# Will this change to a Trainium2 kernel pass its check?

The kernel runs 3 model parts in a row (granite350, mixerl, yuan) on the 8 cores of one Trainium2 chip. It is written with Tile and Bass and kept as a source tree under src/, which a build step joins into one file. The check builds it, runs it in the instruction-level simulator with the race detector on, and compares the outputs with a reference. The source before the change passes.

## The change

~~~diff
--- a/src/common/exchange.py
+++ b/src/common/exchange.py
@@ -22,7 +22,7 @@
             rank = core % 8
             if rank:
                 peer = get_cc_xor_peer_info(core, rank)
-                self.cc.remote_dma(out[:, rank, :], src, remote_sem=sem, pid=peer.peer_pid, routing_id=peer.peer_routing_id, dma_engine_mask=peer.peer_dma_mask)
+                self.cc.remote_dma(out[:, rank - 1, :], src, remote_sem=sem, pid=peer.peer_pid, routing_id=peer.peer_routing_id, dma_engine_mask=peer.peer_dma_mask)
             else:
                 masks = [get_cc_xor_peer_info(core + r, r).peer_dma_mask for r in range(1, 8)]
                 self.cc.wait_inc(sem, sum(bin(m).count("1") for m in masks), acquire=[out])
--- a/src/granite350/attention.py
+++ b/src/granite350/attention.py
@@ -18,34 +18,33 @@
         scores.unit(S, nc, k, 0, t)
     S.pe.wait(*st.ready[1][0])
     scores.rows(S, nc, k, 0)
-    nothing = [lambda: None]
+    nothing = lambda: None
     for kv in range(4):
-        units = [lambda t=t: scores.unit(S, nc, k, kv + 1, t) for t in scores.ORDER]
-        if kv == 0:
-            between = nothing + units + [lambda: (scores.rows(S, nc, k, 1), project(S, nc, k))]
-        elif kv == 1:
-            between = [lambda: turn(S, nc, k)] + units + [lambda: scores.rows(S, nc, k, 2)]
-        elif kv == 2:
-            between = units + nothing + [lambda: scores.rows(S, nc, k, 3)]
-        else:
-            between = nothing + [lambda: flip(S, nc, k, 0)] + 4 * nothing
+        u = [lambda t=t: scores.unit(S, nc, k, kv + 1, t) for t in scores.ORDER]
+        rows = lambda: scores.rows(S, nc, k, kv + 1)
+        between = [
+            [nothing, lambda: project(S, nc, k), u[0], u[1], lambda: (u[2](), u[3]()), rows],
+            [lambda: turn(S, nc, k), u[0], u[1], u[2], u[3], rows],
+            [u[0], u[1], u[2], u[3], rows, nothing],
+            [nothing, lambda: flip(S, nc, k, 0), nothing, nothing, nothing, nothing],
+        ][kv]
         probs.head(S, nc, k, kv, between)
     nc.scalar.preload_act_table(ACT.Silu)
     S.leave(S.pe, m.hT, k.stream.tiles["w_q1"], m.kall, m.kT, m.qT, m.mrow, m.vx, m.qr, m.mixN, c.ident, c.mask, c.maskT, c.zeros, *m.p)
-    S.leave(S.act, m.kT, m.qT, *m.p)
-    S.leave(S.dve, m.kT, m.qT, m.mrow, m.mixN, m.mixT, m.small, m.rope_a, m.rope_b, k.cos, k.sin)
-    S.leave(S.pool, m.qr, m.rope_a, m.rope_b)
+    S.leave(S.act, m.kT, m.qT, m.q2, m.small, *m.p)
+    S.leave(S.dve, m.kT, m.qT, m.mrow, m.mixN, m.mixT, m.small)
+    S.leave(S.pool, m.qr, m.q2, m.rope_a, m.rope_b, k.cos, k.sin)
 def project(S, nc, k):
     st = k.attn
-    S.pe.wait(S.dve, st.max_done[6])
-    st.rotated = query.second(S, nc, k, 1)
-    st.bank1 = S.dve.n
+    S.pe.wait(S.dve, st.max_done[3])
+    st.bank3, st.rotated = query.second(S, nc, k, 3)
+    st.ready[1].append(st.bank3)
 def turn(S, nc, k):
     st = k.attn
     S.pe.wait(S.dve, st.max_done[7])
     marks = keys.turn(S, nc, k, 1, 0)
     marks += [query.turn(S, nc, k, kv, kv, st.rotated) for kv in (2, 3)]
-    st.ready[2] = st.ready[3] = [*marks, (S.dve, st.bank1)]
+    st.ready[2] = st.ready[3] = marks
 def flip(S, nc, k, kp):
     m, c, st = k.g, k.consts, k.attn
     S.pe.wait(S.dve, st.max_done[15])
--- a/src/granite350/plan.py
+++ b/src/granite350/plan.py
@@ -32,8 +32,9 @@
         hid=[at("mixN", f"hid{i}", [128, 512], at=1024 * i) for i in range(2)],
         junk=at("qT", "junk", [128, 1024]),
         part=at("part", "part", [128, 1024]),
-        xr=ar.place("g_xr", [128, 1026], BF, RECV + 36352),
-        got=ar.place("g_got", [128, 1024], BF, RECV + 36352 + 2080),
+        q2=at("xo", "q2", [128, 512], F32),
+        xr=ar.place("g_xr", [128, 1026], BF, RECV + 36928),
+        got=ar.place("g_got", [128, 1024], BF, RECV + 36928 + 2080),
         kall=ar.place("g_kall", [128, 8, 256], BF, RECV),
         vall=ar.place("g_vall", [128, 8, 256], BF, RECV + 4096),
     )
--- a/src/granite350/query.py
+++ b/src/granite350/query.py
@@ -1,6 +1,6 @@
 from src.common import transpose, warm
 from src.common.matmul import accumulate
-from src.common.types import BF
+from src.common.types import ACT, ALU, BF
 from src.granite350 import rope
 def first(S, nc, k):
     m, ar = k.g, k.arena
@@ -14,9 +14,15 @@
     S.leave(S.dve, m.rope_a, m.rope_b, m.qr, m.qT, m.small, k.cos, k.sin, ar.pairs[0], ar.pairs[3])
     S.leave(S.act, m.qT, ar.pairs[3])
 def second(S, nc, k, bank):
-    S.dve.wait(S.pe, project(S, nc, k, 1, bank))
-    S.pool.wait(S.dve, S.dve.mark(products(nc, k, 1, bank)))
-    return S.pool, S.pool.mark(combine(nc.gpsimd, k, 1))
+    m = k.g
+    S.act.wait(S.pe, project(S, nc, k, 1, bank))
+    emptied = S.act.mark(nc.scalar.activation(m.q2[:], k.arena.bank(bank), ACT.Copy, scale=k.r1))
+    S.pool.wait(S.act, emptied)
+    q, half = m.q2[:].rearrange("p (h e) -> p h e", e=32), slice(512, 1024)
+    for out, table in ((m.rope_a, k.cos), (m.rope_b, k.sin)):
+        last = nc.gpsimd.tensor_tensor(out[:, half].rearrange("p (h e) -> p h e", e=32), q, table[:].unsqueeze(1).broadcast_to((128, 16, 32)), op=ALU.mult)
+    S.pool.settle(last)
+    return (S.act, emptied), (S.pool, S.pool.mark(combine(nc.gpsimd, k, 1)))
 def project(S, nc, k, n, bank):
     wq = k.stream.tiles[f"w_q{n}"]
     return accumulate(S, nc, k.arena.bank(bank), [(k.g.hT[:, i, :], wq[:, i, :]) for i in range(8)])
--- a/src/mixerl/channels.py
+++ b/src/mixerl/channels.py
@@ -1,18 +1,18 @@
 from src.common import norms, transpose
 from src.common.matmul import accumulate
-from src.common.types import ACT, BF
+from src.common.types import ACT, BF, F32
 from src.mixerl import config as C
 NORM_BANKS = (4, 5, 0)
 def norm(S, nc, k, tiles):
     m, c, ar = k.m, k.consts, k.arena
     stats = {j: m.small[:, 16 * j : 16 * j + 16] for j in tiles}
-    power = {}
     for j in tiles:
-        S.pool.wait(S.dve, norms.mean_var(S, nc, m.x2full[:, :, j, :], stats[j]))
-        power[j] = norms.rsqrt(S, nc, stats[j][:, 13:14], stats[j][:, 13:14], 1.0, C.EPS, c.half[:])
+        last = nc.vector.bn_aggr(stats[j][:, 12:14], m.x2full[:, :, 384 + 12 * j : 396 + 12 * j].bitcast(F32))
+    S.pool.wait(S.dve, S.dve.mark(last))
+    var = m.small[:, 16 * tiles[0] : 16 * tiles[-1] + 16].rearrange("p (j s) -> p j s", s=16)[:, :, 13]
+    S.dve.wait(S.pool, norms.rsqrt(S, nc, var, var, 1.0, C.EPS, c.half[:].broadcast_to((128, len(tiles)))))
     for j in tiles:
-        S.dve.wait(S.pool, power[j])
-        h = S.dve.mark(norms.apply(nc, m.hj[j][:].rearrange("p (c f) -> p c f", c=8), m.x2full[:, :, j, :], stats[j]))
+        h = S.dve.mark(norms.apply(nc, m.hj[j][:].rearrange("p (c f) -> p c f", c=8), m.x2full[:, :, 128 * j : 128 * j + 128], stats[j]))
         S.pe.wait(S.dve, h)
         out = ar.bank(NORM_BANKS[j]).bitcast(BF)
         cols = m.hj[j][:].rearrange("p (q i) -> p i q", i=8)
--- a/src/mixerl/plan.py
+++ b/src/mixerl/plan.py
@@ -11,7 +11,7 @@
         hj=[at("kT", f"hj{i}", [128, 1024], at=2048 * i) for i in range(3)],
         hT=at("qT", "hT", [128, 8, 384], wide=True),
         gc=at("vx", "gc", [128, 4, 384]),
-        x2b=at("vx", "x2b", [128, 3, 128], at=3072),
+        x2b=at("vx", "x2b", [128, 420], at=3072),
         part=[at("rope_a", "part0", [128, 8, 2, 128]), at("hT", "part1", [128, 8, 1, 128])],
         gt=at("mixT", "gt", [128, 4, 128]),
         x2=at("part", "x2", [128, 3, 128], F32),
@@ -20,16 +20,20 @@
         b_up=at("small2", "b_up", [128, 4], F32, 256),
         xt=recv(8192, "xt", [128, 3, 128]),
         ht=recv(8960, "ht", [128, 3, 128]),
-        x2full=recv(9728, "x2full", [128, 8, 3, 128]),
-        got=[recv(15872, "got0", [128, 8, 2, 128]), recv(19968, "got1", [128, 8, 1, 128])],
-        y1=[recv(22016, "y1a", [128, 8, 2, 128]), recv(26112, "y1b", [128, 8, 1, 128])],
+        x2full=recv(9728, "x2full", [128, 8, 420]),
+        got=[recv(16448, "got0", [128, 8, 2, 128]), recv(20544, "got1", [128, 8, 1, 128])],
+        y1=[recv(22592, "y1a", [128, 8, 2, 128]), recv(26688, "y1b", [128, 8, 1, 128])],
     )
-def loads(stream, w):
+def loads(stream, w, *names):
     tok = [
         (w["w_tu0"].rearrange("(k p) n -> p k n", p=128), lambda t: t[:, 0:1536].rearrange("p (k n) -> p k n", k=3)),
         (w["w_td0"].rearrange("(k p) n -> p k n", p=128), lambda t: t[:, 1536:3072].rearrange("p (k n) -> p k n", k=4)),
     ]
-    stream.add("m_tok", [128, 3072], tok)
-    stream.add("m_up", [128, 8, 512], [(w["w_c0up"].rearrange("(p k) n -> p k n", p=128), lambda t: t[:])])
-    stream.add("m_down", [128, 4, 1024], [(w["w_c0down"].rearrange("(k p) n -> p k n", p=128), lambda t: t[:])])
+    every = {
+        "m_tok": ([128, 3072], tok),
+        "m_up": ([128, 8, 512], [(w["w_c0up"].rearrange("(p k) n -> p k n", p=128), lambda t: t[:])]),
+        "m_down": ([128, 4, 1024], [(w["w_c0down"].rearrange("(k p) n -> p k n", p=128), lambda t: t[:])]),
+    }
+    for name in names:
+        stream.add(name, *every[name])
 
--- a/src/mixerl/tokens.py
+++ b/src/mixerl/tokens.py
@@ -1,4 +1,4 @@
-from src.common.types import ACT, ALU
+from src.common.types import ACT, ALU, F32
 def run(S, nc, k):
     m, ar = k.m, k.arena
     for vec, op in ((k.g_t, ALU.mult), (k.b_t, ALU.add)):
@@ -22,7 +22,10 @@
                 done.append(S.pe.mark(last))
     for j in range(3):
         S.dve.wait(S.pe, done[j])
-        last = nc.vector.scalar_tensor_tensor(m.x2b[:, j, :], ar.bank(4 + j)[:, 0:128], k.b_td[:, j : j + 1], m.xt[:, j, :], op0=ALU.add, op1=ALU.add)
+        last = nc.vector.scalar_tensor_tensor(m.x2b[:, 128 * j : 128 * j + 128], ar.bank(4 + j)[:, 0:128], k.b_td[:, j : j + 1], m.xt[:, j, :], op0=ALU.add, op1=ALU.add)
+    S.dve.settle(last)
+    for j in range(3):
+        last = nc.vector.bn_stats(m.x2b[:, 384 + 12 * j : 396 + 12 * j].bitcast(F32), m.x2b[:, 128 * j : 128 * j + 128])
     S.dve.mark(last)
     S.leave(S.dve, m.x2b)
     for j in range(3):
--- a/src/schedule.py
+++ b/src/schedule.py
@@ -7,7 +7,7 @@
 from src.common.section import Beats
 from src.common.stream import Stream
 from src.common import warm
-from src.common.types import BF
+from src.common.types import BF, I32
 from src.granite350 import attention, front, mixout, mlp, query
 from src.granite350 import config as granite_config
 from src.granite350 import plan as granite_plan
@@ -41,8 +41,10 @@
     k.stream = Stream(ar, tc)
     granite_plan.loads(k.stream, k.w)
     yuan_plan.loads_in(k.stream, yw, range(0, 2))
-    mixer_plan.loads(k.stream, mw)
-    yuan_plan.loads_in(k.stream, yw, range(2, 8))
+    mixer_plan.loads(k.stream, mw, "m_tok", "m_up")
+    yuan_plan.loads_in(k.stream, yw, range(2, 6))
+    mixer_plan.loads(k.stream, mw, "m_down")
+    yuan_plan.loads_in(k.stream, yw, range(6, 8))
     yuan_plan.loads_down(k.stream, yw)
     k.beats = Beats(tc)
     k.sems = {n: tc.alloc_semaphore(f"in_{n}") for n in ("x", "cos", "sin", "gains", "late", "rows", *k.rows)}
@@ -72,14 +74,13 @@
             mixout.run(S, nc, k)
             mlp.own(S, nc, k)
         ex.pair(g.xr[:], g.xo[:])
-        k.stream.batch("y_in3", behind=(g.xr,), sent=(g.xo,))
+        k.stream.batch("y_in5", behind=(g.xr,), sent=(g.xo,))
         with k.beats.section("granite_other") as S:
             mlp.carry(k)
             S.act.wait(S.dve, c.turn_rows(S, nc, k.arena.bank(3)))
             mlp.hidden(S, nc, k, 1, lambda: yuan_fold.run(S, nc, k, (0, 1)))
             mlp.down(S, nc, k, lambda: yuan_fold.run(S, nc, k, (2, 3)))
         ex.pair(g.got[:], g.part[:])
-        k.stream.batch("y_in7")
         with k.beats.section("granite_rest") as S:
             mlp.rest(S, nc, k)
         with k.beats.section("granite_output") as S:
@@ -95,8 +96,8 @@
         fold(k, 4, 5)
         with k.beats.section("mixer_tokens") as S:
             tokens.run(S, nc, k)
-        ex.send(m.x2full[:].rearrange("p c j f -> p c (j f)"), m.x2b[:].rearrange("p j f -> p (j f)"), repeat="R p f -> S p R f")
-        fold(k, 5, 7)
+        ex.send(m.x2full[:].bitcast(I32), m.x2b[:].bitcast(I32), repeat="R p f -> S p R f")
+        fold(k, 5, 6)
         waiting(k, 6, 60)
         k.stream.batch("y_down2", behind=(m.x2full,), sent=(m.x2b,))
         with k.beats.section("mixer_channels") as S:
@@ -104,7 +105,7 @@
         ex.send(flat(m.got[0]), flat(m.part[0], True), rearrange="R p (S f) -> S p R f")
         with k.beats.section("mixer_second_up") as S:
             channels.second_up(S, nc, k)
-        fold(k, 7, 8)
+        fold(k, 6, 8)
         waiting(k, 6, 40)
         with k.beats.section("mixer_output0") as S:
             output.run(S, nc, k, 0)
@@ -116,16 +117,17 @@
         with k.beats.section("yuan_hidden") as S:
             yuan_norm.turn(S, nc, k)
             hidden.run(S, nc, k)
+            hidden.down(S, nc, k, 0)
         ex.gather(y.y0[:], g.y0[:])
+        for t in range(2):
+            nc.sync.dma_start(out=y.res[:, t, :], in_=m.y1[0][:, bass.ds((k.pid_sp % 4) * 2, 2), t, :])
+        ex.send(y.got[0][:], y.part[0][:], rearrange="R p (S f) -> S p R f")
         with k.beats.section("mixer_output1") as S:
             output.run(S, nc, k, 1)
         ex.send(flat(m.y1[1]), m.y1o[1][:].rearrange("p j f -> p (j f)"), repeat="R p f -> S p R f")
-        for t in range(2):
-            nc.sync.dma_start(out=y.res[:, t, :], in_=m.y1[0][:, bass.ds((k.pid_sp % 4) * 2, 2), t, :])
-        for t in range(2):
-            with k.beats.section(f"yuan_down{t}") as S:
-                hidden.down(S, nc, k, t)
-            ex.send(y.got[t][:], y.part[t][:], rearrange="R p (S f) -> S p R f")
+        with k.beats.section("yuan_down1") as S:
+            hidden.down(S, nc, k, 1)
+        ex.send(y.got[1][:], y.part[1][:], rearrange="R p (S f) -> S p R f")
         for t in range(2):
             with k.beats.section(f"yuan_output{t}") as S:
                 yuan_output.run(S, nc, k, t)
@@ -150,12 +152,12 @@
     for j in range(8):
         rows = outs[0][128 * j : 128 * j + 128, :].rearrange("(c i) d -> i c d", c=8)
         nc.sync.dma_start(out=rows[:, 0, :], in_=g.y0[16 * j : 16 * j + 16, :])
-        nc.sync.dma_start(out=rows[:, 1:8, :], in_=y.y0[16 * j : 16 * j + 16, 1:8, :])
+        nc.sync.dma_start(out=rows[:, 1:8, :], in_=y.y0[16 * j : 16 * j + 16])
     for j in range(3):
         dst = outs[1][128 * j : 128 * j + 128, :].rearrange("p (c f) -> p c f", c=8)
         nc.sync.dma_start(out=dst, in_=m.y1[j // 2][:, :, j % 2, :])
     for t in range(2):
         dst = outs[2][128 * t : 128 * t + 128, :].rearrange("p (c f) -> p c f", c=8)
         nc.sync.dma_start(out=dst[:, 0, :], in_=y.out[t][:])
-        nc.sync.dma_start(out=dst[:, 1:8, :], in_=y.y2[t][:, 1:8, :])
+        nc.sync.dma_start(out=dst[:, 1:8, :], in_=y.y2[t][:])
 
--- a/src/yuan/hidden.py
+++ b/src/yuan/hidden.py
@@ -4,27 +4,32 @@
 from src.yuan import norm
 def run(S, nc, k):
     m, ar = k.y, k.arena
-    k.hid_done = []
+    k.hid_done, marks = [], []
     w = [k.stream.tiles[f"y_in{i}"] for i in range(8)]
     for mark in k.yT_ready:
         S.pe.wait(*mark)
+    def products(b):
+        a, n = C.HID[b]
+        if b >= 2:
+            S.pe.wait(S.dve, k.hid_done[b - 2])
+        outs = [ar.bank(2 * (b % 2) + q)[0:n, 0:256] for q in range(2)]
+        marks.append([accumulate(S, nc, out, [(w[i][:, q, a : a + n], m.yT[:, i, :]) for i in range(8)]) for q, out in enumerate(outs)])
+    products(0)
+    products(1)
+    norm.factors(S, nc, k)
+    S.dve.wait(S.act, k.rb_ready)
     for b, (a, n) in enumerate(C.HID):
         gate, up = (ar.bank(2 * (b % 2) + q)[0:n, 0:256] for q in range(2))
         tg, tu, sg = (x[b % 2][0:n, :] for x in (m.tg, m.tu, m.sg))
-        if b >= 2:
-            S.pe.wait(S.dve, k.hid_done[b - 2])
-        marks = [accumulate(S, nc, out, [(w[i][:, q, a : a + n], m.yT[:, i, :]) for i in range(8)]) for q, out in enumerate((gate, up))]
-        if b == 0:
-            norm.factors(S, nc, k)
-            S.dve.wait(S.act, k.rb_ready)
-        S.dve.wait(S.pe, marks[0])
-        g = S.dve.mark(nc.vector.tensor_tensor(tg, gate, m.rb[0:n, :], op=ALU.mult))
-        S.act.wait(S.dve, g)
+        S.dve.wait(S.pe, marks[b][0])
+        S.act.wait(S.dve, S.dve.mark(nc.vector.tensor_tensor(tg, gate, m.rb[0:n, :], op=ALU.mult)))
         s = S.act.mark(nc.scalar.activation(sg, tg, ACT.Silu))
-        S.dve.wait(S.pe, marks[1])
+        S.dve.wait(S.pe, marks[b][1])
         S.dve.settle(nc.vector.tensor_tensor(tu, up, m.rb[0:n, :], op=ALU.mult))
         S.dve.wait(S.act, s)
         k.hid_done.append(S.dve.mark(nc.vector.tensor_tensor(m.hid[0:n, b, :], tu, sg, op=ALU.mult)))
+        if b + 2 < len(C.HID):
+            products(b + 2)
     S.leave(S.pe, m.yT, *w, *ar.pairs[0:2])
     S.leave(S.act, *m.sg, *m.tg)
     S.leave(S.dve, m.rb, m.hid, *m.tg, *m.tu, *m.sg, *ar.pairs[0:2])
@@ -35,6 +40,8 @@
         pairs = []
         for b, (a, n) in enumerate(C.HID):
             w = k.stream.tiles[f"y_down{b // 2}"]
+            if t == 0:
+                S.pe.wait(S.dve, k.hid_done[b])
             pairs.append((m.hid[0:n, b, 128 * t : 128 * t + 128], w[0:n, b % 2, 512 * q : 512 * q + 512]))
         p = accumulate(S, nc, bank, pairs)
         line, copy = ((S.act, nc.scalar.copy), (S.dve, nc.vector.tensor_copy))[q % 2]
--- a/src/yuan/norm.py
+++ b/src/yuan/norm.py
@@ -1,5 +1,5 @@
 from src.common import norms, transpose
-from src.common.types import BF
+from src.common.types import ALU, BF
 from src.yuan import config as C
 def turn(S, nc, k):
     m, c, ar = k.y, k.consts, k.arena
@@ -13,9 +13,9 @@
         line, copy = ((S.act, nc.scalar.copy), (S.dve, nc.vector.tensor_copy))[h]
         line.wait(S.pe, p)
         k.yT_ready.append((line, line.mark(copy(m.yT[:, 4 * h : 4 * h + 4, :].rearrange("p i t -> p (i t)"), bank))))
-    for t in range(2):
-        ss = norms.square_sum(S, nc, m.junk[t][:].rearrange("p (c f) -> p c f", c=8), y1[:, :, t, :], m.small[:, t : t + 1])
-    S.pool.wait(S.act, ss)
+    rows = [(m.junk[t][:].rearrange("p (c f) -> p c f", c=8), y1[:, :, t, :], m.small[:, t : t + 1]) for t in range(2)]
+    S.pool.wait(S.act, norms.square_sum(S, nc, *rows[0]))
+    S.pool.wait(S.dve, S.dve.mark(nc.vector.tensor_tensor_reduce(rows[1][0], rows[1][1], rows[1][1], 1.0, 0.0, ALU.mult, ALU.add, rows[1][2])))
     k.r_ready = norms.rsqrt(S, nc, m.small[:, 2:4], m.small[:, 0:2], 1 / C.HALF, C.EPS, c.half[:].broadcast_to((128, 2)))
 def factors(S, nc, k):
     m, c, ar = k.y, k.consts, k.arena
@@ -29,7 +29,7 @@
     S.act.wait(S.pe, S.pe.mark(p))
     k.rb_ready = S.act.mark(nc.scalar.copy(m.rb[:], out))
     S.leave(S.pe, k.m.y1[0], m.rt, c.ident, c.ident32, *ar.pairs[2:4])
-    S.leave(S.act, k.m.y1[0], m.yT, *m.junk, m.small, m.rb, *ar.pairs[2:4])
-    S.leave(S.dve, m.yT, m.rt, m.small, ar.pairs[2])
+    S.leave(S.act, k.m.y1[0], m.yT, m.junk[0], m.small, m.rb, *ar.pairs[2:4])
+    S.leave(S.dve, k.m.y1[0], m.junk[1], m.yT, m.rt, m.small, ar.pairs[2])
     S.leave(S.pool, m.small, c.half)
 
--- a/src/yuan/plan.py
+++ b/src/yuan/plan.py
@@ -20,9 +20,9 @@
         res=at("hT", "res", [128, 2, 256]),
         out=[at("kr", "out0", [128, 256]), at("v", "out1", [128, 256])],
         small=at("small", "small", [128, 8], F32),
-        got=[recv(28160 + 4096 * i, f"got{i}", [128, 8, 256]) for i in range(2)],
-        y0=recv(36352, "y0all", [128, 8, 1024]),
-        y2=[recv(4096 * i, f"y2all{i}", [128, 8, 256]) for i in range(2)],
+        got=[recv(28736 + 4096 * i, f"got{i}", [128, 8, 256]) for i in range(2)],
+        y0=recv(36928, "y0all", [128, 7, 1024]),
+        y2=[recv(4096 * i, f"y2all{i}", [128, 7, 256]) for i in range(2)],
     )
 def loads_in(stream, w, blocks):
     for i in blocks:
~~~

## Review

The change shifts receive offsets, alters the gather slots, and reorders streams and sections. In which order do the sections, sends and batches of src/schedule.py stand before the change, up to granite_other?

~~~text
$ cat -n src/schedule.py | sed -n '1,80p'
1	from contextlib import ExitStack
2	from types import SimpleNamespace
3	import concourse.bass as bass
4	from src.common.arena import CONST, RECV, Arena, Region
5	from src.common.consts import Consts
6	from src.common.exchange import Exchange
7	from src.common.section import Beats
8	from src.common.stream import Stream
9	from src.common import warm
10	from src.common.types import BF
11	from src.granite350 import attention, front, mixout, mlp, query
12	from src.granite350 import config as granite_config
13	from src.granite350 import plan as granite_plan
14	from src.mixerl import channels, hand, output, tokens
15	from src.mixerl import fold as mixer_fold
16	from src.mixerl import plan as mixer_plan
17	from src.yuan import fold as yuan_fold
18	from src.yuan import hidden
19	from src.yuan import norm as yuan_norm
20	from src.yuan import output as yuan_output
21	from src.yuan import plan as yuan_plan
22	def setup(tc, ins, stack):
23	    nc = tc.nc
24	    k = SimpleNamespace(nc=nc)
25	    k.arena = ar = Arena(nc, stack)
26	    k.w = {n.removeprefix("granite350_"): v for n, v in ins.items() if n.startswith("granite350_")}
27	    mw = {n.removeprefix("mixerl_"): v for n, v in ins.items() if n.startswith("mixerl_")}
28	    yw = {n.removeprefix("yuan_"): v for n, v in ins.items() if n.startswith("yuan_")}
29	    k.pid_sp, k.pid_pool = nc.sync.partition_id(), nc.gpsimd.partition_id()
30	    k.g, k.m, k.y = granite_plan.tensors(ar), mixer_plan.tensors(ar), yuan_plan.tensors(ar)
31	    region = Region(ar, CONST, RECV)
32	    k.consts = c = Consts(region, granite_config.BIG)
33	    k.cos, k.sin = region("cos", [128, 32], BF, 2), region("sin", [128, 32], BF, 2)
34	    k.g_t, k.b_t, k.b_dn = (region(n, [128, 128], BF, 2) for n in ("g_t", "b_t", "b_dn"))
35	    k.b_c16 = region("b_c16", [128, 8], BF, 2)
36	    k.rows = {"g_t": (k.g_t, mw["g_t0"]), "b_t": (k.b_t, mw["b_t0"]), "b_dn": (k.b_dn, mw["b_c0down"])}
37	    k.g_a, k.g_m = (c.gain(k.w[n], granite_plan.ORDER) for n in ("g_a", "g_m"))
38	    k.g_c, k.b_c = (c.gain(mw[n], "(p k) -> p k") for n in ("g_c0", "b_c0"))
39	    k.b_tu, k.b_td, k.b_up, k.g_y = (c.turned(v) for v in (mw["b_tu0"], mw["b_td0"], mw["b_c0up"], yw["g_m"]))
40	    k.ss1, k.r1, k.ss2, k.r2 = (k.g.small[:, i : i + 1] for i in range(4))
41	    k.stream = Stream(ar, tc)
42	    granite_plan.loads(k.stream, k.w)
43	    yuan_plan.loads_in(k.stream, yw, range(0, 2))
44	    mixer_plan.loads(k.stream, mw)
45	    yuan_plan.loads_in(k.stream, yw, range(2, 8))
46	    yuan_plan.loads_down(k.stream, yw)
47	    k.beats = Beats(tc)
48	    k.sems = {n: tc.alloc_semaphore(f"in_{n}") for n in ("x", "cos", "sin", "gains", "late", "rows", *k.rows)}
49	    return k
50	def run(tc, ins, outs):
51	    nc = tc.nc
52	    with ExitStack() as stack:
53	        k = setup(tc, ins, stack)
54	        g, m, y, c = k.g, k.m, k.y, k.consts
55	        buffers = [g.kall, g.vall, g.xr, g.got, m.xt, m.ht, m.x2full, *m.got, *m.y1, *y.got, y.y0, *y.y2]
56	        stack.enter_context(tc.manual_schedule())
57	        ex = Exchange(tc, stack, buffers, 16)
58	        gains = [(eng, c.gains[i], k.sems[n], list(c.gain_loads(2 * i, 2 * i + 2))) for i, (eng, n) in enumerate(((nc.scalar, "gains"), (nc.sync, "late")))]
59	        rows = (nc.sync, c.raw, k.sems["rows"], list(c.row_loads()))
60	        own = [(nc.sync, tile, k.sems[n], [(tile[:], src[:].unsqueeze(0).broadcast_to((128, 128)))]) for n, (tile, src) in k.rows.items()]
61	        cos, sin = (front.own_rows(k, n, t) for n, t in (("cos", k.cos), ("sin", k.sin)))
62	        k.stream.batch(gains[0], front.own_rows(k, "x", g.x), "wkv", cos, sin, "w_q0")
63	        with k.beats.section("granite_front") as S:
64	            front.run(S, nc, k)
65	        ex.send(g.kall[:], g.kr[:], repeat="R (j i) f -> S (R i) j f", sizes={"i": 16})
66	        ex.send(g.vall[:], g.v[:], repeat="R (j i) f -> S (R i) j f", sizes={"i": 16})
67	        with k.beats.section("granite_query") as S:
68	            query.first(S, nc, k)
69	        k.stream.batch("w_q1", "w_o1", gains[1], rows, *own, "y_in1", behind=(g.kall, g.vall), sent=(g.kr, g.v))
70	        with k.beats.section("granite_own") as S:
71	            attention.run(S, nc, k)
72	            mixout.run(S, nc, k)
73	            mlp.own(S, nc, k)
74	        ex.pair(g.xr[:], g.xo[:])
75	        k.stream.batch("y_in3", behind=(g.xr,), sent=(g.xo,))
76	        with k.beats.section("granite_other") as S:
77	            mlp.carry(k)
78	            S.act.wait(S.dve, c.turn_rows(S, nc, k.arena.bank(3)))
79	            mlp.hidden(S, nc, k, 1, lambda: yuan_fold.run(S, nc, k, (0, 1)))
80	            mlp.down(S, nc, k, lambda: yuan_fold.run(S, nc, k, (2, 3)))
~~~

Lines 55 to 80 show the manual schedule, the Exchange with 16 as its last argument, and the batches up to granite_other. How does src/common/arena.py place named tiles, what are the sizes, and are overlays checked?

~~~text
$ cat -n src/common/arena.py | sed -n '1,41p'
1	from src.common.types import F32, U8
2	SLOT, SLOTS = 8192, 13
3	RING, CONST, RECV, WORK = 0, 106496, 110592, 163328
4	END = 212832
5	CELLS = dict(
6	    x=2048, y0=2048, hT=2048, rope_a=4096, rope_b=4096, kr=512, v=512, qr=2048, vx=4160, kT=8192, qT=4096, p=4096,
7	    mixT=2048, mixN=2048, small=512, small2=512, xs=2080, xo=2080, part=2048,
8	)
9	class Arena:
10	    def __init__(self, nc, stack):
11	        self.nc = nc
12	        self.base = -(-nc.sbuf_base // 32) * 32
13	        stack.enter_context(nc.sbuf_tensor("arena", [128, END], U8))
14	        at, self.cells = WORK, {}
15	        for name, size in CELLS.items():
16	            self.cells[name] = (at, at + size)
17	            at += size
18	        assert at <= END, at
19	        self.pairs = [nc.alloc_psum_tensor(f"pair{i}", [128, 1024], F32) for i in range(4)]
20	    def place(self, name, shape, dtype, offset):
21	        return self.nc.alloc_sbuf_tensor_at(name, list(shape), dtype, offset=self.base + offset)
22	    def cell(self, cell, name, shape, dtype, at=0, wide=False):
23	        a, b = self.cells[cell]
24	        size = 4 if dtype == F32 else 2
25	        for d in shape[1:]:
26	            size *= d
27	        assert wide or a + at + size <= b, (name, at, size)
28	        return self.place(name, shape, dtype, a + at)
29	    def bank(self, i):
30	        return self.pairs[i // 2][:, 512 * (i % 2) : 512 * (i % 2) + 512]
31	class Region:
32	    def __init__(self, arena, start, end):
33	        self.arena, self.at, self.end = arena, start, end
34	    def __call__(self, name, shape, dtype, size):
35	        n = size
36	        for d in shape[1:]:
37	            n *= d
38	        t = self.arena.place(name, shape, dtype, self.at)
39	        self.at += -(-n // 32) * 32
40	        assert self.at <= self.end, (name, self.at, self.end)
41	        return t
~~~

src/common/arena.py gives xo 2080 and vx 4160 in CELLS, and ring slots of 8192 bytes; the asserts cover the end of the work area, of a cell (unless wide) and of a region, not an overlap. x2b grows from 768 to 840 bytes (420 times 2). Who else lies in xo, vx, hT and small in src/granite350/plan.py, and what batches does it load?

~~~text
$ cat -n src/granite350/plan.py | sed -n '1,60p'
1	from types import SimpleNamespace
2	from src.common.arena import RECV
3	from src.common.types import BF, F32
4	ORDER = "(h p k) -> p h k"
5	def tensors(ar):
6	    def at(cell, name, shape, dtype=BF, at=0):
7	        return ar.cell(cell, "g_" + name, shape, dtype, at)
8	    return SimpleNamespace(
9	        x=at("x", "x", [128, 1024]),
10	        y0=at("y0", "y0", [128, 1024]),
11	        hT=at("hT", "hT", [128, 8, 128]),
12	        rope_a=at("rope_a", "rope_a", [128, 1024], F32),
13	        rope_b=at("rope_b", "rope_b", [128, 1024], F32),
14	        kr=at("kr", "kr", [128, 256]),
15	        v=at("v", "v", [128, 256]),
16	        qr=at("qr", "qr", [128, 1024]),
17	        vx=at("vx", "vx", [128, 8, 4, 65]),
18	        kT=at("kT", "kT", [128, 4, 8, 128]),
19	        qT=at("qT", "qT", [128, 4, 8, 4, 16]),
20	        p=[at("p", f"p{i}", [128, 512], at=1024 * i) for i in range(4)],
21	        mixT=at("mixT", "mixT", [128, 2, 4, 128]),
22	        mixN=at("mixN", "mixN", [128, 2, 4, 2, 64]),
23	        small=at("small", "small", [128, 64], F32),
24	        mrow=at("small", "mrow", [128, 16], at=256),
25	        junk0=at("mixT", "junk0", [128, 1024]),
26	        x1=at("rope_a", "x1", [128, 1024], F32),
27	        hidT=at("rope_b", "hidT", [128, 4, 4, 128]),
28	        x1b=at("qr", "x1b", [128, 1024]),
29	        xs=at("xs", "xs", [128, 1024]),
30	        xo=at("xo", "xo", [128, 1026]),
31	        sg=[at("p", f"sg{i}", [128, 512], F32, 2048 * i) for i in range(2)],
32	        hid=[at("mixN", f"hid{i}", [128, 512], at=1024 * i) for i in range(2)],
33	        junk=at("qT", "junk", [128, 1024]),
34	        part=at("part", "part", [128, 1024]),
35	        xr=ar.place("g_xr", [128, 1026], BF, RECV + 36352),
36	        got=ar.place("g_got", [128, 1024], BF, RECV + 36352 + 2080),
37	        kall=ar.place("g_kall", [128, 8, 256], BF, RECV),
38	        vall=ar.place("g_vall", [128, 8, 256], BF, RECV + 4096),
39	    )
40	def tile(x, t):
41	    return x.rearrange("p (h c k) -> p h k c", h=2, k=4)[:, t // 4, t % 4, :]
42	def loads(stream, w):
43	    def rows(name, h, cols=slice(0, 1024)):
44	        return w[name].rearrange("(h p k) n -> p h k n", h=2, k=4)[:, h, :, cols]
45	    kv = []
46	    for q, n in enumerate(("w_k", "w_v")):
47	        kv.append((w[n].rearrange("(h p k) n -> p h (k n)", h=2, k=4), lambda t, q=q: t[:, q].rearrange("p (h k) n -> p h (k n)", h=2)))
48	    stream.add("wkv", [128, 2, 8, 256], kv)
49	    for n in range(2):
50	        parts = [(rows("w_q", h, slice(512 * n, 512 * n + 512)), lambda t, h=h: t[:, 4 * h : 4 * h + 4, :]) for h in range(2)]
51	        stream.add(f"w_q{n}", [128, 8, 512], parts)
52	    wo = w["w_o"].rearrange("(kp kv g e) n -> kp kv e g n", kp=2, kv=2, g=4)
53	    for kp in range(2):
54	        stream.add(f"w_o{kp}", [128, 4, 1024], [(wo[kp, kv], lambda t, kv=kv: t[64 * kv : 64 * kv + 64]) for kv in range(2)])
55	    for name in ("w_gate", "w_up"):
56	        for h in range(2):
57	            stream.add(f"{name}{h}", [128, 4, 1024], [(rows(name, h), lambda t: t[:])])
58	    down = w["w_down"].rearrange("(f p k) n -> f p k n", f=2, k=4)
59	    for f in range(2):
60	        stream.add(f"w_down{f}", [128, 4, 1024], [(down[f], lambda t: t[:])])
~~~

The plan puts g_xo [128, 1026] in xo, g_xr at RECV+36352 and g_got 2080 bytes behind it, and adds eleven stream entries wkv to w_down1 before the y_in and mixer ones. How does src/common/stream.py assign its ring slots and order a batch's loads behind a receive?

~~~text
$ cat -n src/common/stream.py | sed -n '1,30p'
1	from src.common.arena import SLOT, SLOTS
2	from src.common.types import BF
3	RINGS = 16
4	class Stream:
5	    def __init__(self, arena, tc):
6	        self.tc, self.nc, self.arena, self.n, self.batches = tc, tc.nc, arena, 0, 0
7	        self.sems = [tc.alloc_semaphore(f"ring{i}") for i in range(RINGS)]
8	        self.plan, self.tiles = [], {}
9	    def add(self, name, shape, parts, slot=None):
10	        self.plan.append((name, shape, parts, len(self.plan) % SLOTS if slot is None else slot))
11	    def batch(self, *items, behind=(), sent=()):
12	        self.batches += 1
13	        done = {}
14	        with self.tc.tile_critical(name=f"stream{self.batches}", done=done):
15	            if behind:
16	                self.nc.sync.keepalive_nop([self.nc.sync.lower_ap(b[:]) for b in behind])
17	                self.nc.sync.clobber_nop([self.nc.sync.lower_ap(b[:]) for b in sent])
18	            for item in items:
19	                for eng, tile, sem, copies in self._upto(item) if isinstance(item, str) else [item]:
20	                    for out, src in copies:
21	                        eng.dma_start(out=out, in_=src).then_inc(sem, 16)
22	                    done.setdefault((sem, 16 * len(copies)), []).extend([tile[:], *(b[:] for b in (*behind, *sent))])
23	                    behind = sent = ()
24	    def _upto(self, last):
25	        name = None
26	        while name != last:
27	            name, shape, parts, slot = self.plan[self.n]
28	            tile = self.tiles[name] = self.arena.place(name, shape, BF, SLOT * slot)
29	            yield self.nc.sync, tile, self.sems[self.n % RINGS], [(part(tile), src) for src, part in parts]
30	            self.n += 1
~~~

Where add is given no slot, slots go by plan position modulo 13, and semaphores go by position modulo 16, so positions 13 to 18 now load at the y_in5 batch, likely into slots 0 to 5. Slot 5 still holds w_gate0 by the plan count. Does src/granite350/mlp.py read w_gate0 after granite_own, in hidden with half 1, and what does own release?

~~~text
$ cat -n src/granite350/mlp.py | sed -n '1,80p'
1	from src.common import transpose
2	from src.common.matmul import accumulate
3	from src.common.types import ACT, ALU, BF
4	from src.granite350 import config as C
5	from src.granite350.mixout import factors
6	def own(S, nc, k):
7	    m, ar = k.g, k.arena
8	    k.hid_ready, k.hidT_ready, k.flip_done, k.silu_done = {}, {}, {}, {}
9	    S.act.wait(S.pool, k.r2_ready)
10	    S.dve.wait(S.pool, k.r2_ready)
11	    hidden(S, nc, k, 0, ready=k.x1T_ready)
12	    S.leave(S.pe, m.xs, *[k.stream.tiles[f"{w}{h}"] for w in ("w_gate", "w_up") for h in range(2)], *ar.pairs)
13	    S.leave(S.dve, m.small, *m.hid, *m.sg, *ar.pairs)
14	    S.leave(S.act, m.small, *m.sg, *ar.pairs)
15	def carry(k):
16	    k.hid_ready = dict.fromkeys(k.hid_ready, 0)
17	    k.silu_done = dict.fromkeys(k.silu_done, 0)
18	def hidden(S, nc, k, b, fill=None, ready=(0, 0)):
19	    m = k.g
20	    rows, factor = ((m.xs, k.r2), (m.xr, factors(m.xr)))[b]
21	    for q, name in enumerate(("w_gate", "w_up")):
22	        marks = _products(S, nc, k, b, q, name, rows[:, 0:1024].rearrange("p (k t) -> p k t", k=8), ready)
23	        if b:
24	            S.leave(S.pe, *[k.stream.tiles[f"{name}{h}"] for h in range(2)])
25	        for n in range(2):
26	            (_silu, _product)[q](S, nc, k, 2 * b + n, marks[n], factor)
27	        if (b, q) == (1, 0):
28	            flip(S, nc, k, 0)
29	            flip(S, nc, k, 1)
30	            fill()
31	def _products(S, nc, k, b, q, name, rows, ready):
32	    marks = []
33	    for h in range(2):
34	        w = k.stream.tiles[f"{name}{h}"]
35	        S.pe.wait(S.dve, ready[h])
36	        for n in range(2):
37	            out = k.arena.bank(4 * b + 2 * q + n)
38	            marks.append(accumulate(S, nc, out, [(rows[:, 4 * h + i, :], w[:, i, 512 * n : 512 * n + 512]) for i in range(4)], first=h == 0, last=h == 1))
39	    return marks[2:]
40	def _silu(S, nc, k, f, mark, factor):
41	    m = k.g
42	    S.act.wait(S.pe, mark)
43	    S.act.wait(S.dve, k.hid_ready.get(f - 2, 0))
44	    bank = k.arena.bank(4 * (f // 2) + f % 2)
45	    k.silu_done[f] = S.act.mark(nc.scalar.activation(m.sg[f % 2][:], bank, ACT.Silu, scale=factor))
46	def _product(S, nc, k, f, mark, factor):
47	    m = k.g
48	    S.dve.wait(S.pe, mark)
49	    S.dve.wait(S.act, k.silu_done[f])
50	    S.dve.wait(S.pe, k.flip_done.get(f - 2, 0))
51	    bank = k.arena.bank(4 * (f // 2) + 2 + f % 2)
52	    k.hid_ready[f] = S.dve.mark(nc.vector.scalar_tensor_tensor(m.hid[f % 2][:], bank, factor, m.sg[f % 2][:], op0=ALU.mult, op1=ALU.mult))
53	def flip(S, nc, k, f):
54	    m, c = k.g, k.consts
55	    out = k.arena.bank(f).bitcast(BF)
56	    S.pe.wait(S.dve, k.hid_ready[f])
57	    S.pe.wait(S.act, k.silu_done[f])
58	    units = m.hid[f % 2][:].rearrange("p (c i) -> p i c", i=4)
59	    k.flip_done[f] = transpose.blocks(S, nc, c.ident, [out[:, 128 * i : 128 * i + 128] for i in range(4)], [units[:, i, :] for i in range(4)])
60	    line, copy = ((S.act, nc.scalar.copy), (S.dve, nc.vector.tensor_copy))[f % 2]
61	    line.wait(S.pe, k.flip_done[f])
62	    k.hidT_ready[f] = (line, line.mark(copy(m.hidT[:, f].rearrange("p k t -> p (k t)"), out[:, 0:512])))
63	def _down(S, nc, k, b, n):
64	    m = k.g
65	    for f in range(2):
66	        w = k.stream.tiles[f"w_down{f}"]
67	        S.pe.wait(*k.hidT_ready[2 * b + f])
68	        pairs = [(m.hidT[:, 2 * b + f, i, :], w[:, i, 512 * n : 512 * n + 512]) for i in range(4)]
69	        mark = accumulate(S, nc, k.arena.bank(4 + 2 * b + n), pairs, first=f == 0, last=f == 1)
70	    return mark
71	def down(S, nc, k, fill):
72	    m, ar = k.g, k.arena
73	    S.pe.wait(S.act, k.silu_done[3])
74	    own = _down(S, nc, k, 0, 0)
75	    flip(S, nc, k, 2)
76	    flip(S, nc, k, 3)
77	    fill()
78	    S.dve.wait(S.pe, own)
79	    S.dve.mark(nc.vector.scalar_tensor_tensor(m.x1[:, 0:512], ar.bank(4), C.RESIDUAL, m.x1[:, 0:512], op0=ALU.mult, op1=ALU.add))
80	    for n, line in enumerate((S.act, S.dve)):
~~~

Lines 18 to 39 of mlp.py show that hidden with b equal to 1, run in granite_other, multiplies by the tiles w_gate0 to w_up1 again. How does src/common/section.py build a section, and what becomes of its marks and left tiles?

~~~text
$ cat -n src/common/section.py | sed -n '1,38p'
1	class Line:
2	    def __init__(self, eng, sem):
3	        self.eng, self.sem, self.n, self.met = eng, sem, 0, {}
4	    def mark(self, inst):
5	        inst.then_inc(self.sem, 1)
6	        self.n += 1
7	        return self.n
8	    def settle(self, inst):
9	        self.wait(self, self.mark(inst))
10	        return self.n
11	    def wait(self, line, n):
12	        if n > self.met.get(line, 0):
13	            self.eng.wait_ge(line.sem, n)
14	            self.met[line] = n
15	class Section:
16	    def __init__(self, tc, sems, name):
17	        self.tc, self.name, self.done = tc, name, {}
18	        nc = tc.nc
19	        self.pe, self.act, self.dve, self.pool = (Line(e, s) for e, s in zip((nc.tensor, nc.scalar, nc.vector, nc.gpsimd), sems))
20	    def __enter__(self):
21	        self.body = self.tc.tile_critical(name=self.name, done=self.done)
22	        self.body.__enter__()
23	        return self
24	    def __exit__(self, *exc):
25	        for line in (self.pe, self.act, self.dve, self.pool):
26	            if line.n:
27	                self.done.setdefault((line.sem, line.n), [])
28	        return self.body.__exit__(*exc)
29	    def leave(self, line, *tensors):
30	        if line.n:
31	            self.done.setdefault((line.sem, line.n), []).extend(t[:] for t in tensors)
32	class Beats:
33	    def __init__(self, tc):
34	        self.tc, self.k = tc, 0
35	        self.sets = [[tc.alloc_semaphore(f"{e}{i}") for e in ("pe", "act", "dve", "pool")] for i in range(2)]
36	    def section(self, name):
37	        self.k += 1
38	        return Section(self.tc, self.sets[self.k % 2], name)
~~~

A section is a tile_critical block whose done dict names marks and left tensors; Line.wait counts on alternating semaphore sets. Which pages of docs/ explain tile_critical, done, and the dependencies of tensors that share addresses?

~~~text
$ grep -rnE 'done=|tile_critical\(|alloc_sbuf_tensor_at|same (bytes|address|memory)|share(s)? (bytes|addresses|memory)' docs
(library or docs, not printed)
~~~

The grep pointed to docs/trainium-docs/programming-models/02-tile.md, lines 118 to 163, on sections with done and aliases. Do those lines make a reading section wait for an alias's write?

~~~text
$ cat -n docs/trainium-docs/programming-models/02-tile.md | sed -n '116,172p'
(library or docs, not printed)
~~~

The page says that, with done=, Tile takes tensors that alloc_sbuf_tensor_at placed on shared bytes under different names as aliases and, at a body's edges, orders accesses to them like overlapping accesses to one tensor, so PE in granite_other likely waits for y_in5's load into w_gate0's slot. Which stubs in lib/concourse say that a read through one tensor of bytes last written through another is reported?

~~~text
$ grep -rnE '(written|wrote|writes|holds|read|reads).{0,60}(another|a different|other) tensor|[Uu]ninitialized (SBUF|PSUM|read|memory)|different tensor than' lib/concourse
(library or docs, not printed)
~~~

The grep pointed to lib/concourse/bass_interp_rust.pyi line 462, which says that reads of unwritten bytes or of another tensor's raise by default. What exactly does the surrounding text say about ownership?

~~~text
$ cat -n lib/concourse/bass_interp_rust.pyi | sed -n '445,480p'
(library or docs, not printed)
~~~

By the stub's comment, with the check at its default, a read raises where the bytes are unwritten or another tensor's, which makes w_gate0 read as y_in5 a bad read. In query.py, second formerly used DVE for the rope products and Pool for combine; the change puts an ACT copy into q2 and the products on Pool. In which order do PE, ACT and DVE stand in src/granite350/attention.py around project and turn, and which tensors are left?

~~~text
$ cat -n src/granite350/attention.py | sed -n '1,61p'
1	from src.common import transpose, warm
2	from src.common.types import ACT, BF
3	from src.granite350 import keys, probs, query, scores
4	class State:
5	    def __init__(self):
6	        self.ready, self.vx_ready, self.packs = {}, 0, 0
7	        self.max_done, self.rows_done, self.exp_done, self.values_done = {}, {}, {}, {}
8	        self.normed, self.bank_free, self.mix_ready = {}, {}, {}
9	def run(S, nc, k):
10	    m, c, ar = k.g, k.consts, k.arena
11	    k.attn = st = State()
12	    warm.keep(S, nc, k, 6, 8)
13	    for q, mark in enumerate(keys.turn(S, nc, k, 0, 4)):
14	        st.ready[q] = [mark]
15	    warm.keep(S, nc, k, 6, 6)
16	    st.vx_ready = keys.values(S, nc, k)
17	    for t in scores.ORDER:
18	        scores.unit(S, nc, k, 0, t)
19	    S.pe.wait(*st.ready[1][0])
20	    scores.rows(S, nc, k, 0)
21	    nothing = [lambda: None]
22	    for kv in range(4):
23	        units = [lambda t=t: scores.unit(S, nc, k, kv + 1, t) for t in scores.ORDER]
24	        if kv == 0:
25	            between = nothing + units + [lambda: (scores.rows(S, nc, k, 1), project(S, nc, k))]
26	        elif kv == 1:
27	            between = [lambda: turn(S, nc, k)] + units + [lambda: scores.rows(S, nc, k, 2)]
28	        elif kv == 2:
29	            between = units + nothing + [lambda: scores.rows(S, nc, k, 3)]
30	        else:
31	            between = nothing + [lambda: flip(S, nc, k, 0)] + 4 * nothing
32	        probs.head(S, nc, k, kv, between)
33	    nc.scalar.preload_act_table(ACT.Silu)
34	    S.leave(S.pe, m.hT, k.stream.tiles["w_q1"], m.kall, m.kT, m.qT, m.mrow, m.vx, m.qr, m.mixN, c.ident, c.mask, c.maskT, c.zeros, *m.p)
35	    S.leave(S.act, m.kT, m.qT, *m.p)
36	    S.leave(S.dve, m.kT, m.qT, m.mrow, m.mixN, m.mixT, m.small, m.rope_a, m.rope_b, k.cos, k.sin)
37	    S.leave(S.pool, m.qr, m.rope_a, m.rope_b)
38	def project(S, nc, k):
39	    st = k.attn
40	    S.pe.wait(S.dve, st.max_done[6])
41	    st.rotated = query.second(S, nc, k, 1)
42	    st.bank1 = S.dve.n
43	def turn(S, nc, k):
44	    st = k.attn
45	    S.pe.wait(S.dve, st.max_done[7])
46	    marks = keys.turn(S, nc, k, 1, 0)
47	    marks += [query.turn(S, nc, k, kv, kv, st.rotated) for kv in (2, 3)]
48	    st.ready[2] = st.ready[3] = [*marks, (S.dve, st.bank1)]
49	def flip(S, nc, k, kp):
50	    m, c, st = k.g, k.consts, k.attn
51	    S.pe.wait(S.dve, st.max_done[15])
52	    S.pe.wait(S.dve, st.normed[2 * kp + 1])
53	    marks = []
54	    for half, (line, copy) in enumerate(((S.act, nc.scalar.copy), (S.dve, nc.vector.tensor_copy))):
55	        bank = k.arena.bank(2 * kp + half).bitcast(BF)
56	        srcs = [m.mixN[:, kp, t].rearrange("p a e -> p (a e)") for t in (2 * half, 2 * half + 1)]
57	        line.wait(S.pe, transpose.blocks(S, nc, c.ident, [bank[:, 0:128], bank[:, 128:256]], srcs))
58	        src = bank[:, 0:256].rearrange("p (j g i) -> p g j i", j=4, g=4)
59	        out = m.mixT[:, kp].rearrange("p g (j i) -> p g j i", j=8)[:, :, 4 * half : 4 * half + 4, :]
60	        marks.append((line, line.mark(copy(out, src))))
61	    st.mix_ready[kp] = marks
~~~

attention.py shows project waiting on max_done[6] before it uses bank 1; with the change it waits on max_done[3] before it uses bank 3, and ready[1] gains the ACT mark of bank 3. How does src/granite350/scores.py choose banks and write max_done, and which marks guard its PE writes?

~~~text
$ cat -n src/granite350/scores.py | sed -n '1,29p'
1	from src.common.types import ALU, AX
2	ORDER = (3, 2, 1, 0)
3	def unit(S, nc, k, kv, t):
4	    m, c, st = k.g, k.consts, k.attn
5	    u, turn = 4 * kv + t, 4 * kv + ORDER.index(t)
6	    pair, n = k.arena.pairs[turn % 2], 256 * (t + 1)
7	    S.pe.wait(S.dve, st.max_done.get(turn - 2, 0))
8	    for mark in st.ready[kv]:
9	        S.pe.wait(*mark)
10	    lhsT = m.qT[:, kv, 2 * t : 2 * t + 2].rearrange("p j g i -> p (j g i)")
11	    keys = m.kT[:, kv].rearrange("p b t -> p (b t)")
12	    for a in range(0, n, 512):
13	        b = min(a + 512, n)
14	        nc.tensor.matmul(pair[:, a:b], lhsT=lhsT, rhs=keys[:, a:b], start=True, stop=b < n)
15	    diag = pair[:, 256 * t : n]
16	    last = nc.tensor.matmul(diag, lhsT=c.ident[:], rhs=c.mask[:].rearrange("p b t -> p (b t)"), start=False, stop=True)
17	    S.dve.wait(S.pe, S.pe.mark(last))
18	    inst = nc.vector.tensor_reduce(m.mrow[:, u : u + 1], pair[:, 0:n], axis=AX.X, op=ALU.max, negate=True)
19	    st.max_done[turn] = S.dve.mark(inst)
20	def rows(S, nc, k, kv):
21	    m, c, st = k.g, k.consts, k.attn
22	    out = k.arena.bank(6 + kv % 2)[0:1, :]
23	    S.pe.wait(*st.bank_free.get(kv, (S.dve, 0)))
24	    S.pe.wait(S.dve, st.max_done[4 * kv + 3])
25	    for t in range(4):
26	        u = 4 * kv + t
27	        last = nc.tensor.matmul(out[:, 128 * t : 128 * t + 128], lhsT=m.mrow[:, u : u + 1], rhs=c.ident[:], start=True, stop=True)
28	    S.act.wait(S.pe, S.pe.mark(last))
29	    st.rows_done[kv] = S.act.mark(nc.scalar.copy(m.qT[64:65, kv].rearrange("p j g i -> p (j g i)"), out))
~~~

scores.py puts turn 3 in bank 2 only; project in bank 3 follows max_done[3], and the ready[1] mark of ACT guards turn 5. Slot 5 weighs most: does the check report a bad read of w_gate0 in granite_other?

## Verdict

1. The change puts m_tok, m_up and y_in2 to y_in5 at plan positions 13 to 18 and loads them in the batch before granite_other (schedule.py line 75). Position 18 modulo 13 (stream.py line 10, SLOTS 13) puts y_in5 in slot 5, the slot of w_gate0 (position 5, granite350/plan.py lines 48 to 57).
2. Before, y_in3 at position 17 took slot 4, and slot 5 was overwritten only by the y_in7 batch after granite_other.
3. Now mlp.own leaves w_gate0 (line 12), and y_in5 likely loads then; mlp.hidden with b equal to 1 (line 79 of schedule.py, lines 32 to 38 of mlp.py) still reads w_gate0. By the Tile page such placements are aliases, ordered at the edges of a body with done= like overlapping accesses to one tensor, so PE likely waits for the load: neither race nor cycle. By its stub, the shadow memory by default raises on a read of another tensor's bytes.
4. Closed: q2 takes 2048 of xo's 2080 bytes; x2b ends at 3912 of vx's 4160; receive ranges meet at 16448, 20544, 22592, 26688, 28736 and 36928; project follows max_done[3] and turn 5 waits on bank 3's ACT mark (scores.py lines 7 to 9).
5. Open: the I32 broadcast's encoding and the bn_aggr view, which could refuse the build, and y.res over m.part[1] in hT. All weigh less than step 3.

Forecast: bad read.

## The check

~~~text
tile_stack_granite350_mixerl_yuan.py: 37 modules, 1298 lines
E   concourse.bass_interp.WorkerFailure: Worker process crashed during simulation: 1 (exit code 1), 2 (exit code 1), 3 (exit code 1), 4 (exit code 1), 5 (exit code 1), 6 (exit code 1), 7 (exit code 1), 8 (exit code 1)
E   Worker 1 raised RuntimeError: Attempt to read data for sbuf tensor timed_kernel/w_gate0_398 (id: 110) accessed memory that's potentially conflicting with
E     - timed_kernel/y_in5_1124 (debug: Some(OpDebugInfo(OpDebugInfoData { op_name: None, tensorizer_id: None, filename: Some("tile_stack_granite350_mixerl_yuan.py"), lineno: Some(30), bass_funcname: Some("common_arena__Arena.place"), kernel_name: Some("test_tile_stack_granite350_mixerl_yuan:timed_kernel"), 
E    [len(self.mem_ids) = 129]
E   caused by RuntimeError: in instruction I-1143: OpDebugInfo(OpDebugInfoData { op_name: None, tensorizer_id: None, filename: Some("tile_stack_granite350_mixerl_yuan.py"), lineno: Some(314), bass_funcname: Some("common_matmul__accumulate"), kernel_name: Some("test_tile_stack_granite350_mixerl_yuan:timed_kernel"), 
E   (The other workers' errors are in this exception's `raised`, and on stderr.)
1 failed
~~~

## Finding the cause

The check confirms the bad read: w_gate0 was read where y_in5 was written. The run stopped there, so later parts stay unproved. How do the batches and the pair of g.got stand in the changed src/schedule.py, so that the load of y_in5 can move behind granite_other?

~~~text
$ cat -n src/schedule.py | sed -n '38,108p'
38	    k.g_c, k.b_c = (c.gain(mw[n], "(p k) -> p k") for n in ("g_c0", "b_c0"))
39	    k.b_tu, k.b_td, k.b_up, k.g_y = (c.turned(v) for v in (mw["b_tu0"], mw["b_td0"], mw["b_c0up"], yw["g_m"]))
40	    k.ss1, k.r1, k.ss2, k.r2 = (k.g.small[:, i : i + 1] for i in range(4))
41	    k.stream = Stream(ar, tc)
42	    granite_plan.loads(k.stream, k.w)
43	    yuan_plan.loads_in(k.stream, yw, range(0, 2))
44	    mixer_plan.loads(k.stream, mw, "m_tok", "m_up")
45	    yuan_plan.loads_in(k.stream, yw, range(2, 6))
46	    mixer_plan.loads(k.stream, mw, "m_down")
47	    yuan_plan.loads_in(k.stream, yw, range(6, 8))
48	    yuan_plan.loads_down(k.stream, yw)
49	    k.beats = Beats(tc)
50	    k.sems = {n: tc.alloc_semaphore(f"in_{n}") for n in ("x", "cos", "sin", "gains", "late", "rows", *k.rows)}
51	    return k
52	def run(tc, ins, outs):
53	    nc = tc.nc
54	    with ExitStack() as stack:
55	        k = setup(tc, ins, stack)
56	        g, m, y, c = k.g, k.m, k.y, k.consts
57	        buffers = [g.kall, g.vall, g.xr, g.got, m.xt, m.ht, m.x2full, *m.got, *m.y1, *y.got, y.y0, *y.y2]
58	        stack.enter_context(tc.manual_schedule())
59	        ex = Exchange(tc, stack, buffers, 16)
60	        gains = [(eng, c.gains[i], k.sems[n], list(c.gain_loads(2 * i, 2 * i + 2))) for i, (eng, n) in enumerate(((nc.scalar, "gains"), (nc.sync, "late")))]
61	        rows = (nc.sync, c.raw, k.sems["rows"], list(c.row_loads()))
62	        own = [(nc.sync, tile, k.sems[n], [(tile[:], src[:].unsqueeze(0).broadcast_to((128, 128)))]) for n, (tile, src) in k.rows.items()]
63	        cos, sin = (front.own_rows(k, n, t) for n, t in (("cos", k.cos), ("sin", k.sin)))
64	        k.stream.batch(gains[0], front.own_rows(k, "x", g.x), "wkv", cos, sin, "w_q0")
65	        with k.beats.section("granite_front") as S:
66	            front.run(S, nc, k)
67	        ex.send(g.kall[:], g.kr[:], repeat="R (j i) f -> S (R i) j f", sizes={"i": 16})
68	        ex.send(g.vall[:], g.v[:], repeat="R (j i) f -> S (R i) j f", sizes={"i": 16})
69	        with k.beats.section("granite_query") as S:
70	            query.first(S, nc, k)
71	        k.stream.batch("w_q1", "w_o1", gains[1], rows, *own, "y_in1", behind=(g.kall, g.vall), sent=(g.kr, g.v))
72	        with k.beats.section("granite_own") as S:
73	            attention.run(S, nc, k)
74	            mixout.run(S, nc, k)
75	            mlp.own(S, nc, k)
76	        ex.pair(g.xr[:], g.xo[:])
77	        k.stream.batch("y_in5", behind=(g.xr,), sent=(g.xo,))
78	        with k.beats.section("granite_other") as S:
79	            mlp.carry(k)
80	            S.act.wait(S.dve, c.turn_rows(S, nc, k.arena.bank(3)))
81	            mlp.hidden(S, nc, k, 1, lambda: yuan_fold.run(S, nc, k, (0, 1)))
82	            mlp.down(S, nc, k, lambda: yuan_fold.run(S, nc, k, (2, 3)))
83	        ex.pair(g.got[:], g.part[:])
84	        with k.beats.section("granite_rest") as S:
85	            mlp.rest(S, nc, k)
86	        with k.beats.section("granite_output") as S:
87	            mlp.output(S, nc, k)
88	        early = slice(0, granite_config.EARLY)
89	        ex.send(m.xt[:], g.y0[early, :], rearrange="R (j i) (S f) -> S (R i) j f", sizes={"i": 16})
90	        with k.beats.section("mixer_hand") as S:
91	            hand.run(S, nc, k)
92	        ex.send(m.ht[:], m.hn[early, :], rearrange="R (j i) (S f) -> S (R i) j f", sizes={"i": 16})
93	        with k.beats.section("mixer_wait") as S:
94	            mixer_fold.run(S, nc, k)
95	            between(S, nc, k)
96	        fold(k, 4, 5)
97	        with k.beats.section("mixer_tokens") as S:
98	            tokens.run(S, nc, k)
99	        ex.send(m.x2full[:].bitcast(I32), m.x2b[:].bitcast(I32), repeat="R p f -> S p R f")
100	        fold(k, 5, 6)
101	        waiting(k, 6, 60)
102	        k.stream.batch("y_down2", behind=(m.x2full,), sent=(m.x2b,))
103	        with k.beats.section("mixer_channels") as S:
104	            channels.first(S, nc, k)
105	        ex.send(flat(m.got[0]), flat(m.part[0], True), rearrange="R p (S f) -> S p R f")
106	        with k.beats.section("mixer_second_up") as S:
107	            channels.second_up(S, nc, k)
108	        fold(k, 6, 8)
~~~

The lines show one batch up to y_in5 at line 77, ahead of granite_other at line 78, and none between the pair of g.got at line 83 and granite_rest at line 84. Splitting it at slot 5 leaves y_in4 early. Does the kernel pass when y_in5 loads only after line 83?

The message names a read of w_gate0 that finds bytes of y_in5, in accumulate. stream.py line 10 takes the plan position modulo 13 as the slot of a tile added without one: w_gate0 is position 5. The change moves m_down behind y_in5, which makes y_in5 position 18, and 18 minus 13 is slot 5. Line 77 of schedule.py, changed from y_in3 to y_in5, loads it ahead of granite_other at line 78. mlp.own has left w_gate0 in granite_own, the batch stands behind g.xr, and the read in mlp.hidden with b equal to 1 comes after it in the program. PE therefore reads y_in5's bytes through w_gate0. The old y_in3 batch ended at slot 4, and the removed y_in7 batch wrote slot 5 only after granite_other.

~~~diff
--- a/src/schedule.py
+++ b/src/schedule.py
@@ -74,13 +74,14 @@
             mixout.run(S, nc, k)
             mlp.own(S, nc, k)
         ex.pair(g.xr[:], g.xo[:])
-        k.stream.batch("y_in5", behind=(g.xr,), sent=(g.xo,))
+        k.stream.batch("y_in4", behind=(g.xr,), sent=(g.xo,))
         with k.beats.section("granite_other") as S:
             mlp.carry(k)
             S.act.wait(S.dve, c.turn_rows(S, nc, k.arena.bank(3)))
             mlp.hidden(S, nc, k, 1, lambda: yuan_fold.run(S, nc, k, (0, 1)))
             mlp.down(S, nc, k, lambda: yuan_fold.run(S, nc, k, (2, 3)))
         ex.pair(g.got[:], g.part[:])
+        k.stream.batch("y_in5")
         with k.beats.section("granite_rest") as S:
             mlp.rest(S, nc, k)
         with k.beats.section("granite_output") as S:
~~~

The read of w_gate0 should find its own bytes, since slot 5 is now overwritten after granite_other, and y_in5 is still loaded before fold 5. The kernel likely passes; the parts behind granite_other remain the risk.

~~~text
tile_stack_granite350_mixerl_yuan.py: 37 modules, 1299 lines
Relative error of output 0 in the simulator: 1.540e-03
Relative error of output 1 in the simulator: 3.784e-03
Relative error of output 2 in the simulator: 4.885e-03
1 passed
~~~

The fix was run again with one part left out at a time (lines of the changed kernel):
- src/schedule.py:77: needed; without it: E   IndexError: list index out of range
- src/schedule.py:84: needed; without it: E   KeyError: 'y_in5'

## Why

In src/common/stream.py a tile added without a slot of its own takes its plan position modulo 13 as its slot, so w_gate0 (position 5) and, after the change, y_in5 (position 18) share slot 5. The change loaded y_in5 in the batch ahead of granite_other, where mlp.hidden with b equal to 1 still multiplies by w_gate0. The check stopped at a read of w_gate0 reported as potentially conflicting with y_in5. The patch moved only y_in5, to a batch behind granite_other, and the check passed.

In the source before the change and in the version that passed, the load that replaced w_gate0 in slot 5 (y_in4 and y_in5 respectively) stood in the program after granite_other's reads of w_gate0; in the failing version it stood before them.

Read before the verdict: src/schedule.py:1-80, src/common/arena.py:1-41, src/granite350/plan.py:1-60, src/common/stream.py:1-30, src/granite350/mlp.py:1-80, src/common/section.py:1-38, docs/trainium-docs/programming-models/02-tile.md:116-172, lib/concourse/bass_interp_rust.pyi:445-480, src/granite350/attention.py:1-61, src/granite350/scores.py:1-29.
